# Will this change to a Trainium2 kernel pass its check?

The kernel runs 3 model parts in a row (stable3, qwenmoe, mobilellm) on the 8 cores of one Trainium2 chip. It is written with Tile and Bass and kept as a source tree under src/, which a build step joins into one file. The check builds it, runs it in the instruction-level simulator with the race detector on, and compares the outputs with a reference. The source before the change passes.

## The change

~~~diff
--- a/src/common/arena.py
+++ b/src/common/arena.py
@@ -14,7 +14,7 @@
     "ss_row": ([1, 48], F32), "ss_all": ([8, 48], F32), "h4a": ([128, 8, 48], BF16), "h4b": ([128, 48], BF16), "rdiag": ([48, 48], F32),
     "r4": ([128, 48], F32), "gate4": ([128, 144], F32), "up4": ([128, 144], F32), "silu4": ([128, 144], F32), "hid4": ([128, 3, 48], BF16),
     "part4": ([48, 1152], BF16), "got4": ([48, 8, 144], BF16), "y2": ([48, 144], BF16), "out2": ([48, 1152], BF16),
-    "got1": ([96, 2048], BF16), "ht2": ([128, 8, 192], BF16), "gotf": ([48, 8, 144], BF16), "gq": ([48, 1922], BF16),
+    "probe": ([128, 2], BF16), "probe_all": ([128, 8, 2], BF16), "got1": ([96, 2048], BF16), "ht2": ([128, 8, 192], BF16), "gotf": ([48, 8, 144], BF16), "gq": ([48, 1922], BF16),
     "out0": ([96, 2560], BF16), "out1": ([96, 2048], BF16),
 }
 ZONES = {
--- a/src/common/exchange.py
+++ b/src/common/exchange.py
@@ -3,6 +3,7 @@
 from concourse.replica_groups import get_cc_xor_peer_info
 from src.common.kit import CORES, F32
 LANDINGS = {
+    "probe": ("probe_all",),
     "y0 parts": ("got1",), "h2": ("ht2",), "y0 rows": ("out0",), "y1 parts": ("gotf",), "qkv parts": ("gq",), "mix": ("mt_all",),
     "h4": ("h4a", "h4b", "ss_all"), "mlp parts": ("got4",), "row parts": ("got_a", "got_o"), "y2 rows": ("out2",), "rest rows": ("out0", "out1"),
 }
@@ -18,11 +19,16 @@
     def __exit__(self, *what):
         return self.opened.__exit__(*what)
     def at(self, name):
+        self.name = name
         self.came, self.tensors = self.sem[name], [self.mem[t] for t in LANDINGS[name]]
         return self
     def broadcast(self, dst, src, **pattern):
         return self.cc.remote_dma_broadcast_einops(dst, src, remote_sem=self.came, **pattern)
     def expect(self, count):
+        if self.name in ("probe", "y0 parts", "h2", "y1 parts"):
+            for i in range(8):
+                self.cc.wait_inc(self.came, count // 8, block_collective=True, acquire=[t[:] for t in self.tensors])
+            return
         self.cc.wait_inc(self.came, count, acquire=[t[:] for t in self.tensors])
     def rows_to_owners(self, *pairs):
         n = 0
--- a/src/schedule.py
+++ b/src/schedule.py
@@ -26,11 +26,13 @@
     with mem.stack, tc.manual_schedule(engines={EngineType.Pool, EngineType.SP}), Exchange(kit) as x:
         kit.stream = Stream(kit, loads(ins))
         consts.embed(kit)
+        kit.nc.gpsimd.memset(mem["probe"][:], 0.0)
+        x.at("probe").slots_to_all(mem["probe_all"], mem["probe"])
         first_layer(kit, mem, x)
         second_layer(kit, mem, x)
         third_layer(kit, mem, x)
 def first_layer(kit, mem, x):
-    stable3.run(kit, "qw_gate11")
+    stable3.run(kit, "qw_up11")
     x.at("y0 parts").rows_to_owners((mem["got1"], mem["part1"]))
 def second_layer(kit, mem, x):
     vectors.spread(kit)
~~~

## Review

The change touches arena.py, exchange.py and schedule.py: new probe tiles, eight split waits in expect, and a different stable3 stop name. The first question is what Exchange does in full and where expect is called.

~~~text
$ cat -n src/common/exchange.py | sed -n '1,80p'
1	import concourse.bass as bass
2	from concourse.engine_type import EngineType
3	from concourse.replica_groups import get_cc_xor_peer_info
4	from src.common.kit import CORES, F32
5	LANDINGS = {
6	    "y0 parts": ("got1",), "h2": ("ht2",), "y0 rows": ("out0",), "y1 parts": ("gotf",), "qkv parts": ("gq",), "mix": ("mt_all",),
7	    "h4": ("h4a", "h4b", "ss_all"), "mlp parts": ("got4",), "row parts": ("got_a", "got_o"), "y2 rows": ("out2",), "rest rows": ("out0", "out1"),
8	}
9	class Exchange:
10	    def __init__(self, kit):
11	        self.kit, self.mem = kit, kit.mem
12	        names = dict.fromkeys(t for ts in LANDINGS.values() for t in ts)
13	        self.opened = kit.tc.collective(replica_groups=[list(range(CORES))], shared_outs=[kit.mem[t][:] for t in names], sems=len(LANDINGS))
14	    def __enter__(self):
15	        self.cc = self.opened.__enter__()
16	        self.sem = dict(zip(LANDINGS, self.cc.sems))
17	        return self
18	    def __exit__(self, *what):
19	        return self.opened.__exit__(*what)
20	    def at(self, name):
21	        self.came, self.tensors = self.sem[name], [self.mem[t] for t in LANDINGS[name]]
22	        return self
23	    def broadcast(self, dst, src, **pattern):
24	        return self.cc.remote_dma_broadcast_einops(dst, src, remote_sem=self.came, **pattern)
25	    def expect(self, count):
26	        self.cc.wait_inc(self.came, count, acquire=[t[:] for t in self.tensors])
27	    def rows_to_owners(self, *pairs):
28	        n = 0
29	        for dst, src in pairs:
30	            for half in range(2):
31	                rows = slice(48 * half, 48 * half + 48)
32	                n += self.broadcast(dst[rows, :], src[rows, :], rearrange="R (S t) n -> S (R t) n", sizes={"t": 6})
33	        self.expect(n)
34	    def features_to_owners(self, dst, src, width):
35	        self.expect(self.broadcast(dst[:], src[0:48, :], rearrange="R q (S n) -> S q R n", sizes={"n": width}))
36	    def sequences_to_owners(self, dst, src):
37	        self.expect(self.broadcast(dst[:].bitcast(F32), src[:].bitcast(F32), rearrange="R (S t) n -> S (R t) n", sizes={"t": 6}))
38	    def slots_to_all(self, dst, src):
39	        flat = src[:] if len(src.shape) == 2 else src[:].rearrange("p k t -> p (k t)")
40	        self.expect(self.broadcast(dst[:], flat, repeat="R p f -> S p R f"))
41	    def mine_to_all(self, slots, stack, pay, row, rows):
42	        n = self.broadcast(slots[:], pay[:, 0, :], repeat="R p f -> S p R f")
43	        n += self.broadcast(stack[:], pay[:16, 1, :], repeat="R q f -> S (R q) f")
44	        n += self.broadcast(rows[:], row[:], repeat="R o f -> S (R o) f")
45	        self.expect(n)
46	    def to_rank0(self, pieces):
47	        for arm in self.kit.tc.SwitchCoreId([EngineType.Pool], n=128):
48	            rank = arm.logical % CORES
49	            peer = get_cc_xor_peer_info(arm.logical, rank, node_id_4=arm.node_id_4)
50	            to = {"rid": peer.peer_routing_id, "pnc": peer.peer_pid, "write_sem": self.came.sem}
51	            moves = [([bass.Src(src)], [bass.Dst(place(rank), **to)]) for place, src in pieces]
52	            self.cc.remote_dma_fused([bass.RemoteDMATransfer(pieces=moves, dma_engine_mask=peer.peer_dma_mask)])
53	            if rank == 0:
54	                come = [get_cc_xor_peer_info(arm.logical + r, r, node_id_4=arm.node_id_4).peer_dma_mask for r in range(CORES)]
55	                self.expect(sum(bin(m).count("1") for m in come))
56	def row_pieces(out, src, blocks, width, first=0):
57	    def place(half, n):
58	        return lambda r: out[48 * half + 6 * r:48 * half + 6 * r + 6, first + width * n:first + width * n + width]
59	    return [(place(half, n), src[32 * n + 6 * half:32 * n + 6 * half + 6, 0:width]) for n in range(blocks) for half in range(2)]
~~~

The change touches the arena table with two new probe tiles placed before got1. This look asks how the arena places tiles, in which zones, and whether a tile without a zone entry is accepted.

~~~text
$ cat -n src/common/arena.py | sed -n '1,80p'
1	from contextlib import ExitStack
2	from src.common.consts import WIDTH
3	from src.common.kit import BF16, F32
4	FIXED = {
5	    "tab32": ([128, WIDTH], F32), "tab16": ([128, WIDTH], BF16), "place": ([128, 4, 96], BF16), "minus_half": ([128, 12], F32),
6	    "stat": ([128, 64], F32), "x_all": ([96, 2560], BF16), "vec_in": ([10, 512], BF16), "rows": ([4, 864], BF16), "gates_in": ([96, 3], BF16), "vec1f": ([128, 2, 20], F32),
7	    "hid1": ([128, 7, 96], BF16), "y0": ([128, 512], BF16), "gain2": ([128, 512], BF16), "gates": ([128, 3, 96], F32),
8	    "hid2": ([128, 12, 96], BF16), "part_a": ([96, 1152], BF16), "part_o": ([96, 1408], BF16),
9	    "got_a": ([96, 1152], BF16), "got_o": ([96, 1408], BF16), "y1a": ([96, 384], BF16), "y1b": ([64, 448], BF16), "y0r": ([32, 512], BF16),
10	    "xt": ([128, 2, 48], BF16), "xg": ([128, 2, 48], BF16), "sq3": ([128, 2, 48], F32), "ga": ([128, 2], F32), "turn": ([128, 128], BF16),
11	    "gm": ([128, 2], F32), "qk": ([128, 384], BF16), "v_new": ([32, 384], BF16), "qt": ([128, 3, 4, 6], BF16),
12	    "p": ([108, 193], F32), "pb": ([108, 193], BF16), "pt": ([96, 2, 108], BF16), "dg": ([108, 108], BF16), "pn": ([6, 108], BF16),
13	    "mt": ([128, 9, 6], BF16), "mt_all": ([128, 8, 54], BF16), "x2": ([128, 2, 48], F32), "sq4": ([128, 2, 48], F32), "pay": ([128, 2, 48], BF16),
14	    "ss_row": ([1, 48], F32), "ss_all": ([8, 48], F32), "h4a": ([128, 8, 48], BF16), "h4b": ([128, 48], BF16), "rdiag": ([48, 48], F32),
15	    "r4": ([128, 48], F32), "gate4": ([128, 144], F32), "up4": ([128, 144], F32), "silu4": ([128, 144], F32), "hid4": ([128, 3, 48], BF16),
16	    "part4": ([48, 1152], BF16), "got4": ([48, 8, 144], BF16), "y2": ([48, 144], BF16), "out2": ([48, 1152], BF16),
17	    "got1": ([96, 2048], BF16), "ht2": ([128, 8, 192], BF16), "gotf": ([48, 8, 144], BF16), "gq": ([48, 1922], BF16),
18	    "out0": ([96, 2560], BF16), "out1": ([96, 2048], BF16),
19	}
20	ZONES = {
21	    "low": {
22	        "z1": (0, [96, 2560], BF16), "ht1": (5120, [128, 20, 96], BF16), "silu1": (8960, [128, 672], F32), "part1": (11648, [96, 2048], BF16),
23	        "kt": (0, [128, 18, 194], BF16), "sparse": (7008, [128, 18 * 134], BF16), "pq": (11840, [48, 1922], BF16), 
24	    },
25	    "high": {
26	        "h2": (0, [128, 512], BF16), "h2t": (1024, [128, 16, 12], BF16), "turn_parts": (1408, [128, 2, 128], F32), "sq2": (2432, [128, 512], F32),
27	        "place32": (4480, [128, 4, 96], F32),
28	        "silu2": (0, [128, 2, 288], F32), "tmp2": (2304, [128, 288], F32),
29	    },
30	}
31	RING = 112 * 1024
32	def size_of(shape, dtype):
33	    n = 4 if dtype == F32 else 2
34	    for d in shape[1:]:
35	        n *= d
36	    return -(-n // 32) * 32
37	class Arena:
38	    def __init__(self, nc):
39	        self.nc, self.stack, self.t = nc, ExitStack(), {}
40	        self.start = -(-nc.sbuf_base // 32) * 32
41	        at = 0
42	        for name, (shape, dtype) in FIXED.items():
43	            self.put(name, shape, dtype, at)
44	            at += size_of(shape, dtype)
45	        for uses in ZONES.values():
46	            for name, (offset, shape, dtype) in uses.items():
47	                self.put(name, shape, dtype, at + offset)
48	            at += max(offset + size_of(shape, dtype) for offset, shape, dtype in uses.values())
49	        self.ring_at = at
50	        self.total = at + RING
51	        self.fence = self.stack.enter_context(nc.sbuf_tensor("arena", [128, self.total // 2], BF16))
52	        self.bank = [self.stack.enter_context(nc.psum_tensor(f"bank{i}", [128, 512], F32)) for i in range(8)]
53	    def put(self, name, shape, dtype, at):
54	        self.t[name] = self.nc.alloc_sbuf_tensor_at(name, shape, dtype, offset=self.start + at)
55	        return self.t[name]
56	    def __getitem__(self, name):
57	        return self.t[name]
~~~

The change alters the schedule's start and the name that stable3.run receives in first_layer. This look asks in what order the schedule runs its parts and which steps stand before and after that call.

~~~text
$ cat -n src/schedule.py | sed -n '1,80p'
1	from concourse.engine_type import EngineType
2	from src.common import consts, outputs, vectors
3	from src.common.arena import Arena
4	from src.common.exchange import Exchange, row_pieces
5	from src.common.kit import Kit
6	from src.common.lines import Line
7	from src.common.stream import Stream
8	from src.mobilellm import attend, finish, keys, mlp, out, project
9	from src.mobilellm import config as mobilellm_config
10	from src.mobilellm.config import MINE
11	from src.qwenmoe import config as qwenmoe_config
12	from src.qwenmoe import head
13	from src.qwenmoe import layer as qwenmoe
14	from src.stable3 import config as stable3_config
15	from src.stable3 import layer as stable3
16	from src.stable3 import rest as stable3_rest
17	def loads(ins):
18	    b = qwenmoe_config.loads_down(ins, "b", qwenmoe_config.B)
19	    return (stable3_config.loads(ins) + qwenmoe_config.loads_in(ins) + qwenmoe_config.loads_down(ins, "a", qwenmoe_config.A)
20	            + mobilellm_config.loads_project(ins) + mobilellm_config.loads_past(ins, "k") + mobilellm_config.loads_past(ins, "v")
21	            + b[:2] + mobilellm_config.loads_out(ins) + b[2:] + mobilellm_config.loads_mlp(ins) + stable3_rest.loads(ins))
22	def run(tc, ins, outs):
23	    kit = Kit(tc, ins, outs)
24	    mem = kit.mem = Arena(kit.nc)
25	    kit.lines = {name: Line(tc, name) for name in ("xin", "tab", "vin", "small", "place", "pe", "act", "dve", "pool")}
26	    with mem.stack, tc.manual_schedule(engines={EngineType.Pool, EngineType.SP}), Exchange(kit) as x:
27	        kit.stream = Stream(kit, loads(ins))
28	        consts.embed(kit)
29	        first_layer(kit, mem, x)
30	        second_layer(kit, mem, x)
31	        third_layer(kit, mem, x)
32	def first_layer(kit, mem, x):
33	    stable3.run(kit, "qw_gate11")
34	    x.at("y0 parts").rows_to_owners((mem["got1"], mem["part1"]))
35	def second_layer(kit, mem, x):
36	    vectors.spread(kit)
37	    head.run(kit)
38	    x.at("h2").slots_to_all(mem["ht2"], mem["h2t"])
39	    qwenmoe.run(kit, "mo_k")
40	    x.at("y1 parts").features_to_owners(mem["gotf"], mem["part_a"], MINE)
41	def third_layer(kit, mem, x):
42	    nc, outs = kit.nc, kit.outs
43	    project.run(kit, "qw_down_b1")
44	    x.at("qkv parts").sequences_to_owners(mem["gq"], mem["pq"])
45	    x.at("y0 rows").to_rank0(row_pieces(mem["out0"], mem["y0"], 4, 512))
46	    keys.run(kit)
47	    attend.run(kit, "mo_up")
48	    x.at("mix").slots_to_all(mem["mt_all"], mem["mt"])
49	    qwenmoe.rest_begin(kit)
50	    out.run(kit, "mo_down")
51	    x.at("h4").mine_to_all(mem["h4a"], mem["h4b"], mem["pay"], mem["ss_row"], mem["ss_all"])
52	    qwenmoe.rest_end(kit)
53	    mlp.run(kit, "st_rest")
54	    x.at("mlp parts").features_to_owners(mem["got4"], mem["part4"], MINE)
55	    stable3_rest.run(kit)
56	    x.at("row parts").rows_to_owners((mem["got_a"], mem["part_a"]), (mem["got_o"], mem["part_o"]))
57	    finish.run(kit)
58	    x.at("y2 rows").to_rank0([(lambda r: mem["out2"][:, MINE * r:MINE * r + MINE], mem["y2"][:])])
59	    nc.sync.dma_start(out=outs[2][:, :], in_=mem["out2"][:])
60	    outputs.rows(kit)
61	    x.at("rest rows").to_rank0(row_pieces(mem["out1"], mem["y1a"], 3, 384) + row_pieces(mem["out1"], mem["y1b"], 2, 448, 1152)
62	                               + row_pieces(mem["out0"], mem["y0r"], 1, 512, 2048))
63	    nc.sync.dma_start(out=outs[0][:, :], in_=mem["out0"][:])
64	    nc.sync.dma_start(out=outs[1][:, :], in_=mem["out1"][:])
~~~

The three reads showed expect's single acquire wait, arena placement by offset with FIXED as it was before the probe tiles, and first_layer's order. Hazards: split waits being satisfied early, block_collective blocking Pool, memory growth of the arena, semaphore count, and the new stop in Stream. Where is wait_inc defined, and where is block_collective used?

~~~text
$ grep -rnE 'block_collective|def wait_inc|class .*Collective' lib/concourse
(library or docs, not printed)
~~~

The grep pointed to lib/concourse/tile.py, with TileCollectiveContext at line 603 and wait_inc at line 727. What does a wait in that class count, execute and hold?

~~~text
$ cat -n lib/concourse/tile.py | sed -n '603,682p'
(library or docs, not printed)
~~~

Lines 603 to 682 of tile.py said that the remote-wait markers on a collective's slots are traced on Pool and do not execute without block_collective, and that wait_inc's acquire arguments declare data readiness. What does wait_inc do from line 727?

~~~text
$ cat -n lib/concourse/tile.py | sed -n '683,762p'
(library or docs, not printed)
~~~

This look takes the rest of wait_inc and its announcement in tile.py. Is an acquire of the earlier of several waits on one slot bound to a partial count?

~~~text
$ cat -n lib/concourse/tile.py | sed -n '763,842p'
(library or docs, not printed)
~~~

Tile.py lines 727 to 806 said that an executing wait holds the same collective's later sends on Pool and that later accesses of the acquired buffers wait for the announced arrivals; the sum over splits was not shown there. Which lines of src issue on gpsimd, use the stream, or name semaphores, Pool and SP?

~~~text
$ grep -rnE 'gpsimd|Pool|stream\.|SP\b|nc\.sync|wait_inc|semaphore' src
src/qwenmoe/down.py:23:        w = stream.wait(nc.tensor, load)
src/qwenmoe/down.py:34:        stream.free(mm, load)
src/qwenmoe/down.py:45:            kit.lines["freed"].wait(eng, kit.stream.count_of(f"qw_down_{part}3"))
src/qwenmoe/experts.py:12:            w = stream.wait(nc.tensor, load)
src/qwenmoe/experts.py:21:            stream.free(mm, load)
src/qwenmoe/experts.py:30:    freed.wait(nc.scalar, kit.stream.count_of(f"qw_gate{e}1"))
src/qwenmoe/experts.py:37:    freed.wait(nc.vector, kit.stream.count_of(f"qw_up{e}1"))
src/qwenmoe/layer.py:8:            sec.ends(lines["pool"], lines["pool"].inc(nc.gpsimd.memset(mem[name][:], 0.0)), mem[name])
src/qwenmoe/layer.py:14:                kit.stream.issue(upto, hold=(lines["pe"], began))
src/qwenmoe/head.py:27:        dve.wait(nc.gpsimd, var)
src/qwenmoe/head.py:28:        rstd = pool.inc(nc.gpsimd.tensor_tensor(out=st[:, 42:43], in0=st[:, 41:42], in1=mem["minus_half"][:, 0:1], op=ALU.pow))
src/stable3/down.py:13:            w = stream.wait(nc.tensor, load)
src/stable3/down.py:21:            stream.free(mm, load)
src/stable3/down.py:30:            kit.lines["freed"].wait(eng, kit.stream.count_of("st_down3"))
src/stable3/norm.py:28:    dve.wait(nc.gpsimd, var)
src/stable3/norm.py:29:    return pool.inc(nc.gpsimd.tensor_tensor(out=st[:96, 1:2], in0=st[:96, 34:35], in1=kit.mem["minus_half"][:96, 0:1], op=ALU.pow))
src/stable3/layer.py:8:        kit.x_ready = lines["xin"].inc(nc.sync.dma_start(out=mem["x_all"][:], in_=kit.ins["stable3_x"][:, :]), 16)
src/stable3/layer.py:9:        lines["tab"].inc(nc.sync.dma_start(out=mem["tab32"][:], in_=kit.table[:, 0:WIDTH]), 16)
src/stable3/layer.py:14:        pool.wait(nc.gpsimd, pool.inc(nc.gpsimd.memset(mem["minus_half"][:], -0.5)))
src/stable3/layer.py:15:        kit.stream.issue("st_down3")
src/stable3/layer.py:19:            sec.ends(pool, pool.inc(nc.gpsimd.memset(mem[name][:], 0.0)), mem[name])
src/stable3/layer.py:27:        kit.stream.issue(upto)
src/stable3/rest.py:13:        w = stream.wait(nc.tensor, "st_rest")
src/stable3/rest.py:18:        stream.free(mm, "st_rest")
src/stable3/rest.py:19:        freed.wait(nc.vector, stream.count_of("st_rest"))
src/stable3/gate_up.py:11:            w = stream.wait(nc.tensor, load)
src/stable3/gate_up.py:23:                    stream.free(mm, load)
src/stable3/gate_up.py:31:    freed.wait(nc.scalar, kit.stream.count_of("st_gate4"))
src/stable3/gate_up.py:41:            freed.wait(nc.vector, kit.stream.count_of("st_up4"))
src/mobilellm/mlp.py:11:    dve.wait(nc.gpsimd, var)
src/mobilellm/mlp.py:12:    rstd = pool.inc(nc.gpsimd.tensor_tensor(out=st[:48, 51:52], in0=st[:48, 50:51], in1=mem["minus_half"][:48, 0:1], op=ALU.pow))
src/mobilellm/mlp.py:22:            w = stream.wait(nc.tensor, f"mo_{name}")
src/mobilellm/mlp.py:29:                        stream.issue(upto, hold=(pe, pe.inc(mm)))
src/mobilellm/mlp.py:30:            stream.free(mm, f"mo_{name}")
src/mobilellm/mlp.py:38:            freed.wait(nc.vector, stream.count_of(f"mo_{name}"))
src/mobilellm/mlp.py:46:        w = stream.wait(nc.tensor, "mo_down")
src/mobilellm/mlp.py:54:        stream.free(mm, "mo_down")
src/mobilellm/mlp.py:59:                freed.wait(eng, stream.count_of("mo_down"))
src/mobilellm/project.py:14:        stream.issue(upto, hold=(pe, folded))
src/mobilellm/project.py:25:        w = stream.wait(nc.tensor, "mo_qkv")
(67 lines in all)
~~~

The stop name given to stable3.run goes into the loads of the stream. This look asks how the stream places weights in its ring and what the stop name governs.

~~~text
$ cat -n src/common/stream.py | sed -n '1,80p'
1	from dataclasses import dataclass, field
2	from src.common.arena import RING, size_of
3	from src.common.kit import BF16
4	from src.common.lines import Line
5	SEMS = 16
6	@dataclass
7	class Load:
8	    name: str
9	    shape: list
10	    pieces: object
11	    tensor: object = None
12	    ready: int = 0
13	    line: object = None
14	    after: int = -1
15	    dmas: list = field(default_factory=list)
16	class Stream:
17	    def __init__(self, kit, loads):
18	        self.kit, self.loads, self.issued, self.released = kit, loads, 0, 0
19	        self.by_name = {ld.name: ld for ld in loads}
20	        self.lines = [Line(kit.tc, f"load{i}") for i in range(SEMS)]
21	        for line in self.lines:
22	            kit.lines[line.name] = line
23	        self.freed = kit.lines["freed"] = Line(kit.tc, "freed")
24	        self.plan()
25	    def plan(self):
26	        at, spans, counts = 0, [], [0] * SEMS
27	        for i, ld in enumerate(self.loads):
28	            n = size_of(ld.shape, BF16)
29	            if at + n > RING:
30	                at = 0
31	            ld.tensor = self.kit.mem.put(f"w{i}", ld.shape, BF16, self.kit.mem.ring_at + at)
32	            over = [k for k, (a, b) in enumerate(spans) if a < at + n and at < b]
33	            ld.after = max([i - SEMS] + over)
34	            spans.append((at, at + n))
35	            at += n
36	            ld.line, ld.dmas = self.lines[i % SEMS], ld.pieces(ld.tensor)
37	            counts[i % SEMS] += 16 * len(ld.dmas)
38	            ld.ready = counts[i % SEMS]
39	        for i in range(1, len(self.loads)):
40	            self.loads[i].after = max(self.loads[i].after, self.loads[i - 1].after)
41	    def issue(self, upto, hold=None):
42	        sync = self.kit.nc.sync
43	        if hold:
44	            hold[0].wait(sync, hold[1])
45	        last = self.loads.index(self.by_name[upto])
46	        while self.issued <= last:
47	            ld = self.loads[self.issued]
48	            if ld.after >= 0:
49	                self.freed.wait(sync, ld.after + 1)
50	            for dst, src in ld.dmas:
51	                count = ld.line.inc(sync.dma_start(out=dst, in_=src), 16)
52	            assert count == ld.ready
53	            self.issued += 1
54	    def wait(self, engine, name):
55	        ld = self.by_name[name]
56	        ld.line.wait(engine, ld.ready)
57	        return ld.tensor
58	    def free(self, inst, name):
59	        assert self.loads[self.released].name == name, (name, self.loads[self.released].name)
60	        self.released += 1
61	        self.freed.inc(inst)
62	    def count_of(self, name):
63	        return self.loads.index(self.by_name[name]) + 1
64	    def begin(self):
65	        self.first = self.released, self.issued
66	    def ends(self, sec):
67	        for i in range(self.first[0], self.released):
68	            sec.ends(self.freed, i + 1, self.loads[i].tensor)
69	        for ld in self.loads[max(self.released, self.first[1]):self.issued]:
70	            sec.ends(ld.line, ld.ready, ld.tensor)
~~~

Stream.py showed issue on sync with a wait on freed for ld.after+1, so loading further than gate11 may wait on a release by a later layer. Where in stable3's run does the issue at line 27 stand, and what section surrounds it?

~~~text
$ cat -n src/stable3/layer.py | sed -n '1,60p'
1	from src.common import vectors
2	from src.common.consts import WIDTH
3	from src.common.lines import section
4	from src.stable3 import down, gate_up, norm
5	def run(kit, upto):
6	    nc, mem, lines = kit.nc, kit.mem, kit.lines
7	    with section(kit, "stable3") as sec:
8	        kit.x_ready = lines["xin"].inc(nc.sync.dma_start(out=mem["x_all"][:], in_=kit.ins["stable3_x"][:, :]), 16)
9	        lines["tab"].inc(nc.sync.dma_start(out=mem["tab32"][:], in_=kit.table[:, 0:WIDTH]), 16)
10	        for i, name in enumerate(("stable3_g_m", "stable3_b_m")):
11	            src = kit.ins[name].rearrange("(c f) -> c f", c=5)
12	            lines["vin"].inc(nc.scalar.dma_start(out=mem["vec_in"][5 * i:5 * i + 5, :], in_=src), 16)
13	        pool = lines["pool"]
14	        pool.wait(nc.gpsimd, pool.inc(nc.gpsimd.memset(mem["minus_half"][:], -0.5)))
15	        kit.stream.issue("st_down3")
16	        std = norm.stats(kit)
17	        vectors.load(kit)
18	        for name in ("out0", "out1", "out2"):
19	            sec.ends(pool, pool.inc(nc.gpsimd.memset(mem[name][:], 0.0)), mem[name])
20	        vec = norm.gains(kit)
21	        ready = norm.flip(kit, std, vec)
22	        up_done = gate_up.matmuls(kit, ready)
23	        down.seed(kit)
24	        hid = gate_up.hidden(kit, up_done)
25	        done = down.matmuls(kit, hid)
26	        down.store(kit, done)
27	        kit.stream.issue(upto)
28	        for line in (lines["act"], lines["dve"]):
29	            for name in ("x_all", "stat", "z1", "ht1", "silu1", "hid1", "part1", "tab16", "tab32", "vec_in", "vec1f", "minus_half"):
30	                sec.ends(line, line.total, mem[name])
31	            for b in range(8):
32	                sec.ends(line, line.total, mem.bank[b])
33	        for name in ("rows", "gates_in"):
34	            sec.ends(lines["small"], lines["small"].total, mem[name])
35	        sec.ends(lines["place"], 16, mem["place32"])
~~~

The loads list of stable3 fixes how many ring bytes come before qwenmoe's. Which loads, in which order and shapes, does stable3's config give?

~~~text
$ cat -n src/stable3/config.py | sed -n '1,60p'
1	from src.common.stream import Load
2	D, F = 2560, 864
3	CHUNKS, J = 5, 4
4	TILES = CHUNKS * J
5	HID = [128] * 6 + [96]
6	GATE, UP = (0, 1), (2, 3)
7	FLIP = (4, 5, 6, 7)
8	VEC = 0
9	DOWN = (4, 5, 6, 7)
10	MAIN = 2048
11	PER_LOAD = 2
12	def loads(ins):
13	    out = []
14	    for c in range(CHUNKS):
15	        for name in ("gate", "up"):
16	            w = ins[f"stable3_w_{name}"].rearrange("(c p j) n -> c p (j n)", p=128, j=J)[c]
17	            out.append(Load(f"st_{name}{c}", [128, J * F], lambda t, w=w: [(t[:], w)]))
18	    wd = ins["stable3_w_down"]
19	    for d in range(3):
20	        src = wd[256 * d:256 * d + 256, 0:MAIN].rearrange("(k p) n -> p k n", p=128)
21	        out.append(Load(f"st_down{d}", [128, PER_LOAD, MAIN], lambda t, src=src: [(t[:], src)]))
22	    out.append(Load("st_down3", [96, 1, MAIN], lambda t: [(t[:, 0, :], wd[768:864, 0:MAIN])]))
23	    return out
~~~

The qwenmoe loads include the new stop name qw_up11 and the old qw_gate11. Which order and shapes does qwenmoe's config give to them?

~~~text
$ cat -n src/qwenmoe/config.py | sed -n '1,60p'
1	from src.common.stream import Load
2	D, F = 2048, 352
3	EXPERTS = 4
4	J = 4
5	TILES = 16
6	HID = [128, 128, 96]
7	GATE, UP = (0, 2), (1, 3)
8	HALVES = 2
9	A = [(0, 384), (384, 384), (768, 384)]
10	B = [(1152, 448), (1600, 448)]
11	DOWN_A, DOWN_B = (4, 5, 6), (5, 6)
12	def matrix(ins, name, e):
13	    return ins[f"qwenmoe_w_{name}"][e] if e < 3 else ins[f"qwenmoe_w_s{name[0]}"]
14	def loads_in(ins):
15	    out = []
16	    for e in range(EXPERTS):
17	        for name in ("gate", "up"):
18	            w = matrix(ins, name, e).rearrange("(c p j) n -> p c (j n)", p=128, j=J)
19	            for h in range(HALVES):
20	                src = w[:, 2 * h:2 * h + 2]
21	                out.append(Load(f"qw_{name}{e}{h}", [128, 2, J * F], lambda t, src=src: [(t[:], src)]))
22	    return out
23	def loads_down(ins, part, cols):
24	    first, end = cols[0][0], cols[-1][0] + cols[-1][1]
25	    out = []
26	    for e in range(EXPERTS):
27	        w = matrix(ins, "down", e)[:, first:end]
28	        main, tail = w[0:256].rearrange("(k p) n -> p k n", p=128), w[256:352]
29	        out.append(Load(f"qw_down_{part}{e}", [128, 3, end - first],
30	                        lambda t, main=main, tail=tail: [(t[:, 0:2, :], main), (t[:96, 2, :], tail)]))
31	    return out
~~~

The configs showed fourteen stable3 loads then the qwenmoe loads. Six stable3 releases suffice for qw_up11 by the stream's offsets (qw_up11 lies at 22528 to 28160). The partial waits stay open and are weighed as the main risk. Does the changed kernel end in a semaphore race?

## Verdict

1. The change adds a probe exchange, loads up to qw_up11 instead of qw_gate11 in stable3, and replaces one acquire marker with eight Pool waits of count // 8 on four slots.
2. Ring: stream.py lines 25 to 40 put qw_up10 at 16896 to 22528 and qw_up11 at 22528 to 28160. The latter overlaps st_up1 (20736 to 27648) and st_gate2 (from 27648), loads 3 and 4; index 21-16 gives after 5, so SP waits for six releases. Stable3 has fourteen loads, released in its own section, and Stream.ends names both new tiles. This hazard is closed.
3. Arena: two entries of 32 bytes each shift later tiles by 64 and keep the 32-byte rounding. The SBUF top and the limit on slots (12 instead of 11) were not shown and stay open, likely harmless.
4. Pool order: tile.py lines 745 to 750 and 771 to 773 hold the same collective's later sends behind an executing wait. In exchange.py each call of expect follows its own send, and that send needs no later Pool work, so a deadlock is unlikely.
5. Partial counts: exchange.py line 26 declared the whole count once. Now the first seven waits ask for part of it, while unordered peers raise the same semaphore, so different increments can meet each one. Nothing read orders those arrivals. The value of the broadcast's increment and the detector's rule were not shown, so this stays open and weighs most; the detector likely reports it.

Forecast: semaphore race.

## The check

~~~text
tile_stack_stable3_qwenmoe_mobilellm.py: 29 modules, 1282 lines
E   concourse.bass_interp.WorkerRaceCondition: Worker process crashed during simulation: 1 (exit code 1), 2 (exit code 1), 3 (exit code 1), 4 (exit code 1), 6 (exit code 1), 7 (exit code 1), 8 (exit code 1)
E   Worker 1 raised bass_rust.SemaphoreRace: Pool (I-228) waits for semaphore $110 collective_0_88 >= 2, which can be met by core 1 (I-223) (incremented it to 2) and also by core 0 (I-223) (incremented it to 4): on hardware the wait may pass after either.
E   (The other workers' errors are in this exception's `raised`, and on stderr.)
1 failed
~~~

## Finding the cause

The run ended with SemaphoreRace, so the forecast held: Pool wait I-228 for 2 can be met by increments of core 1 and of core 0. Do the other workers' messages name the same instruction and semaphore, and which source line?

~~~text
$ grep -rnE 'SemaphoreRace|RaceCondition|exchange\.py|schedule\.py|I-228|I-223' check.log
29:bass_rust.SemaphoreRace: Pool (I-228) waits for semaphore $110 collective_0_88 >= 2, which can be met by core 1 (I-223) (incremented it to 2) and also by core 7 (I-223) (incremented it to 4): on hardware the wait may pass after either.
43:bass_rust.SemaphoreRace: Pool (I-228) waits for semaphore $110 collective_0_88 >= 2, which can be met by core 1 (I-223) (incremented it to 2) and also by core 0 (I-223) (incremented it to 4): on hardware the wait may pass after either.
57:bass_rust.SemaphoreRace: Pool (I-228) waits for semaphore $110 collective_0_88 >= 2, which can be met by core 1 (I-223) (incremented it to 2) and also by core 3 (I-223) (incremented it to 4): on hardware the wait may pass after either.
71:bass_rust.SemaphoreRace: Pool (I-228) waits for semaphore $110 collective_0_88 >= 2, which can be met by core 1 (I-223) (incremented it to 2) and also by core 6 (I-223) (incremented it to 6): on hardware the wait may pass after either.
85:bass_rust.SemaphoreRace: Pool (I-228) waits for semaphore $110 collective_0_88 >= 2, which can be met by core 1 (I-223) (incremented it to 2) and also by core 5 (I-223) (incremented it to 12): on hardware the wait may pass after either.
101:bass_rust.SemaphoreRace: core 7 (I-223) increments semaphore 110:collective_0_88 from 2 to 4 and is ordered neither after Pool (I-228)'s wait for it >= 2 nor after core 1 (I-223) (incremented it to 2), which that wait counted: on hardware it may land first and be what that wait saw instead.
115:bass_rust.SemaphoreRace: Pool (I-228) waits for semaphore $110 collective_0_88 >= 2, which can be met by core 1 (I-223) (incremented it to 2) and also by core 2 (I-223) (incremented it to 8): on hardware the wait may pass after either.
129:E   concourse.bass_interp.WorkerRaceCondition: Worker process crashed during simulation: 1 (exit code 1), 2 (exit code 1), 3 (exit code 1), 4 (exit code 1), 6 (exit code 1), 7 (exit code 1), 8 (exit code 1)
130:E   Worker 1 raised bass_rust.SemaphoreRace: Pool (I-228) waits for semaphore $110 collective_0_88 >= 2, which can be met by core 1 (I-223) (incremented it to 2) and also by core 0 (I-223) (incremented it to 4): on hardware the wait may pass after either.
~~~

src now holds the changed kernel. How does the changed expect in exchange.py read, line by line?

~~~text
$ cat -n src/common/exchange.py | sed -n '18,48p'
18	        return self
19	    def __exit__(self, *what):
20	        return self.opened.__exit__(*what)
21	    def at(self, name):
22	        self.name = name
23	        self.came, self.tensors = self.sem[name], [self.mem[t] for t in LANDINGS[name]]
24	        return self
25	    def broadcast(self, dst, src, **pattern):
26	        return self.cc.remote_dma_broadcast_einops(dst, src, remote_sem=self.came, **pattern)
27	    def expect(self, count):
28	        if self.name in ("probe", "y0 parts", "h2", "y1 parts"):
29	            for i in range(8):
30	                self.cc.wait_inc(self.came, count // 8, block_collective=True, acquire=[t[:] for t in self.tensors])
31	            return
32	        self.cc.wait_inc(self.came, count, acquire=[t[:] for t in self.tensors])
33	    def rows_to_owners(self, *pairs):
34	        n = 0
35	        for dst, src in pairs:
36	            for half in range(2):
37	                rows = slice(48 * half, 48 * half + 48)
38	                n += self.broadcast(dst[rows, :], src[rows, :], rearrange="R (S t) n -> S (R t) n", sizes={"t": 6})
39	        self.expect(n)
40	    def features_to_owners(self, dst, src, width):
41	        self.expect(self.broadcast(dst[:], src[0:48, :], rearrange="R q (S n) -> S q R n", sizes={"n": width}))
42	    def sequences_to_owners(self, dst, src):
43	        self.expect(self.broadcast(dst[:].bitcast(F32), src[:].bitcast(F32), rearrange="R (S t) n -> S (R t) n", sizes={"t": 6}))
44	    def slots_to_all(self, dst, src):
45	        flat = src[:] if len(src.shape) == 2 else src[:].rearrange("p k t -> p (k t)")
46	        self.expect(self.broadcast(dst[:], flat, repeat="R p f -> S p R f"))
47	    def mine_to_all(self, slots, stack, pay, row, rows):
48	        n = self.broadcast(slots[:], pay[:, 0, :], repeat="R p f -> S p R f")
~~~

The log showed seven reports on the same wait I-228 and semaphore collective_0_88, with increments by cores 7, 0, 3, 6, 5 and 2 as rivals to core 1's; its lines named no source line. Does one executing wait for the whole count remove the race and let the later exchanges pass?

Each message names Pool's I-228, a wait for collective_0_88 >= 2, which core 1's I-223 met first, while I-223 of cores 0, 2, 3, 5, 6 or 7 also raises the semaphore with no order to it. Lines 29 and 30 of exchange.py, added by the change, split an exchange's count into eight Pool waits of count // 8. The peers send independently, so the first wait, for two, may pass after any peer's increment by two. The old line, now line 32, declared the whole count at once, which leaves no choice of increments. I-228 is likely the first of the probe's eight waits, the earliest exchange in schedule.py. The other three names in line 28 take the same split.

~~~diff
--- a/src/common/exchange.py
+++ b/src/common/exchange.py
@@ -26,8 +26,7 @@
         return self.cc.remote_dma_broadcast_einops(dst, src, remote_sem=self.came, **pattern)
     def expect(self, count):
         if self.name in ("probe", "y0 parts", "h2", "y1 parts"):
-            for i in range(8):
-                self.cc.wait_inc(self.came, count // 8, block_collective=True, acquire=[t[:] for t in self.tensors])
+            self.cc.wait_inc(self.came, count, block_collective=True, acquire=[t[:] for t in self.tensors])
             return
         self.cc.wait_inc(self.came, count, acquire=[t[:] for t in self.tensors])
     def rows_to_owners(self, *pairs):
~~~

The kernel likely passes: on each of the four slots Pool executes one wait for the full count, which needs every announced increment, so no rival increment remains. The probe, the blocking waits and the earlier load of qw_up11 stay. A remaining risk is a wait order on Pool that the first run stopped too early to show.

~~~text
tile_stack_stable3_qwenmoe_mobilellm.py: 29 modules, 1281 lines
Relative error of output 0 in the simulator: 3.066e-03
Relative error of output 1 in the simulator: 4.716e-03
Relative error of output 2 in the simulator: 6.292e-03
1 passed
~~~

## Why

In src/common/exchange.py the changed expect split the count of four exchanges ("probe", "y0 parts", "h2", "y1 parts") into eight executing Pool waits of count // 8 on one semaphore each. The run stopped with SemaphoreRace: Pool's I-228 waited for collective_0_88 >= 2, which core 1's I-223 met, while the messages name I-223 of core 0, 2, 3, 5, 6 or 7 as an unordered rival. I-228 is likely the probe's first wait; the messages name no source line, and the runs do not show whether the other three exchanges would have failed alone. With one executing wait for the whole count instead, and the probe and qw_up11 kept, the check passed. In these runs the version with counts split into eight executing waits failed, while the whole count in one wait_inc held, with block_collective or without.

Read before the verdict: src/common/exchange.py:1-80, src/common/arena.py:1-80, src/schedule.py:1-80, lib/concourse/tile.py:603-682, lib/concourse/tile.py:683-762, lib/concourse/tile.py:763-842, src/common/stream.py:1-80, src/stable3/layer.py:1-60, src/stable3/config.py:1-60, src/qwenmoe/config.py:1-60.
